# Will this change to a Trainium2 kernel pass its check?

The kernel runs 3 model parts in a row (t5enc, olmod, granited) on the 8 cores of one Trainium2 chip. It is written with Tile and Bass and kept as a source tree under src/, which a build step joins into one file. The check builds it, runs it in the instruction-level simulator with the race detector on, and compares the outputs with a reference. The source before the change passes.

## The change

~~~diff
--- a/src/common/exchange.py
+++ b/src/common/exchange.py
@@ -3,7 +3,6 @@
 from src.common.types import CORES, ENG, GROUPS
 SLOTS = "R p f -> S p R f"
 STACK = "R p f -> S (R p) f"
-SCATTER = "R p (S f) -> S p R f"
 RING = 48
 def halves(t, n, first=0):
     return lambda half: t[first + n * half : first + n * (half + 1)]
@@ -33,10 +32,6 @@
         sem = self._sem()
         inc = self.cc.remote_dma_broadcast_einops(every, mine, remote_sem=sem, repeat=pattern)
         self.cc.wait_inc(sem, inc, acquire=[every])
-    def scatter(self, every, mine, pattern=SCATTER):
-        sem = self._sem()
-        inc = self.cc.remote_dma_broadcast_einops(every, mine, remote_sem=sem, rearrange=pattern)
-        self.cc.wait_inc(sem, inc, acquire=[every])
     def _send(self, arm, sem, targets, rows):
         transfers = []
         for pa, engine, source, target in targets:
@@ -44,13 +39,16 @@
             form = bass.DmaForm("packet", rows=rows)
             transfers.append(bass.RemoteDMATransfer(dma_engine_mask=1 << engine, pieces=[([bass.Src(source)], [to])], forms=[form]))
         self.cc.remote_dma_fused(transfers)
-    def gather_pairs(self, every, source, target, rows=32):
+    def pairs(self, every, source, target, rows=32):
         sem = self._sem()
         for arm in self.tc.SwitchCoreId([ENG.Pool], n=128):
             mine = rank_of(arm)
-            sends = [(pa, e, source(h), target(mine, h)) for pa, engines in peers_of(arm) for h, e in enumerate(engines)]
+            peers = enumerate(peers_of(arm))
+            sends = [(pa, e, source(peer, h), target(mine, h)) for peer, (pa, engines) in peers for h, e in enumerate(engines)]
             self._send(arm, sem, sends, rows)
         self.cc.wait_inc(sem, 2 * CORES, acquire=[every[:]])
+    def gather_pairs(self, every, source, target, rows=32):
+        self.pairs(every, lambda peer, half: source(half), target, rows)
     def to_rank0(self, target, mine, every=None):
         if self.parts == 0:
             self.far = self._sem()
--- a/src/common/handover.py
+++ b/src/common/handover.py
@@ -1,13 +1,19 @@
 import concourse.bass as bass
-from src.common.types import D, I32
+from src.common.types import I32, OWN
 def columns_to_rows(exchange, rows, mine):
     exchange.gather(rows[:], mine[: rows.shape[0], :])
-def halves_to_rows(nc, rows, halves, n):
-    half = D // 2
-    flat = halves[:].rearrange("p r n -> p (r n)")
-    nc.vector.tensor_copy(rows[:n, :half], flat[:n])
-    nc.scalar.copy(rows[:n, half:], flat[64 : 64 + n])
-def copy_own(nc, out, every, width):
-    pid = nc.gpsimd.partition_id()
+def halves_to_columns(nc, ps, halves, n, ident):
+    flat, chunks = halves[:].rearrange("p r n -> p (r n)"), ps.shape[1]
+    for c in range(chunks):
+        for first in (0, 64):
+            rows = slice(first, first + n)
+            nc.tensor.transpose(ps[first : first + 64, c, :], flat[rows, c::chunks], ident[rows, rows])
+def own_of_halves(nc, out, halves, pid):
+    flat, n = halves[:].rearrange("p r n -> p (r n)"), out.shape[0]
+    nc.gpsimd.tensor_copy(out.bitcast(I32), flat[:n, bass.ds((pid % 4) * OWN, OWN)].bitcast(I32))
+def select_half(nc, out, ident, pid):
+    rows, n = out.shape
+    nc.gpsimd.tensor_copy(out, ident[:rows, bass.ds((pid // 4) * 64, n)])
+def copy_own(nc, out, every, width, pid):
     nc.gpsimd.tensor_copy(out.bitcast(I32), every[:, bass.ds(pid * width, width)].bitcast(I32))
 
--- a/src/common/program.py
+++ b/src/common/program.py
@@ -9,6 +9,11 @@
         self.exchange = Exchange(tc)
         self.sems = {}
         self.const = {}
+        self.pid = None
+    def index(self):
+        if self.pid is None:
+            self.pid = self.nc.gpsimd.partition_id()
+        return self.pid
     def sem(self, name):
         if name not in self.sems:
             self.sems[name] = self.tc.alloc_semaphore(name)
--- a/src/granited/config.py
+++ b/src/granited/config.py
@@ -6,7 +6,6 @@
 E = 64
 HID = 512
 KT_PITCH = 130
-ROWS = BATCH + 2 * LAYERS
 EPS = 1e-5
 START, FIRST = 4, 12
 BATCHES = (2, 3, 3, 3, 2, 3, 3, 2, 0, 0, 0, 0)
--- a/src/granited/consts.py
+++ b/src/granited/consts.py
@@ -1,4 +1,5 @@
 from src.common.consts import filled, rotation, rows_to_columns
+from src.common.transpose import columns, transposes
 from src.common.types import BF16, D, F32, P
 from src.granited.config import BATCH, E, EPS, KCH, KT_PITCH, LAYERS
 def build_constants(k):
@@ -44,6 +45,11 @@
     v.tensor_copy(k.rot_q0[0:64], full[0:64])
     k.nc.scalar.copy(k.rot_q1[64:128], full[64:128])
     v.tensor_scalar_mul(k.rot_k[0:64], full[0:64], 8.0)
+def transpose_gains(k):
+    ps = k.ps("mm", [P, KCH, 2 * LAYERS], BF16)
+    transposes(k.nc, ps, columns(k.gain_rows, KCH), k.const["ident"])
+    k.gains = k.sb("gains", [P, KCH, 2 * LAYERS], BF16)
+    k.nc.vector.tensor_copy(k.gains[:], ps[:])
 def gain_tile(k, name, layer):
     t = k.sb("gain_" + name, [P, KCH, BATCH], BF16)
     row = layer + (LAYERS if name == "g_m" else 0)
--- a/src/granited/inputs.py
+++ b/src/granited/inputs.py
@@ -1,6 +1,6 @@
 from src.common.stream import Load, LoadList, by_chunk, by_partition
 from src.common.types import BF16, OWN, P
-from src.granited.config import BATCH, BATCHES, E, HID, KCH, LAYERS, ROWS
+from src.granited.config import BATCHES, E, HID, KCH, LAYERS
 def load_list(k):
     k.w, units = {}, []
     for l in range(LAYERS):
@@ -35,11 +35,10 @@
     t = _tile(k, ("wd", l, a), "wd", [KCH, OWN], 2 * (l % 2) + a)
     return [Load(t, k.ins["w_down"][l].rearrange("(a p c) n -> a p c n", a=2, c=KCH)[a])]
 def load_small(k):
-    k.rows = k.sb("rows", [ROWS, KCH * P], BF16)
+    k.gain_rows = k.sb("gain_rows", [2 * LAYERS, KCH * P], BF16)
     k.angles = k.sb("angles", [1, 2, 32], BF16)
     loads = [Load(k.angles, k.ins[name][:, :], part=k.angles[:, i, :]) for i, name in enumerate(("cos", "sin"))]
     for i, name in enumerate(("g_a", "g_m")):
-        first = BATCH + LAYERS * i
-        loads.append(Load(k.rows, k.ins[name][:, :], part=k.rows[first : first + LAYERS, :]))
+        loads.append(Load(k.gain_rows, k.ins[name][:, :], part=k.gain_rows[LAYERS * i : LAYERS * (i + 1), :]))
     k.stream.small("granited_rows", loads, k.nc.scalar)
 
--- a/src/granited/keys.py
+++ b/src/granited/keys.py
@@ -3,10 +3,10 @@
 from src.common.types import BF16, P
 from src.granited.config import E, KCH
 ALL_BLOCKS = [(t, h) for t in range(2) for h in range(2)]
-def key_blocks(k, kc, blocks):
+def key_blocks(k, kc, blocks, ring="kt"):
     nc, kt = k.nc, k.kt
     copied = ["copied_dve", "copied_act"]
-    banks = [k.ps("kt", [P, 8, P], BF16) for _ in range(min(2, len(blocks)))]
+    banks = [k.ps(ring, [P, 8, P], BF16) for _ in range(min(2, len(blocks)))]
     out = []
     with Pipeline(k, "key_blocks") as pipe:
         pipe.done("turned", kc, k.const["ident"])
--- a/src/granited/plan.py
+++ b/src/granited/plan.py
@@ -9,7 +9,10 @@
     "wv": place(G.at + 2048, 2048),
     "vc": place(G.at + 4096, 8192),
     "wkv": place(M.at + 8192, 4096),
-    "rows": place(M.at + 8192, 4096),
+    "gain_rows": place(M.at + 8192, 4096),
+    "gains": place(H.end - 192, 192),
+    "gain_g_a": place(H.end - 1216, 1024),
+    "own_half": place(H.end - 1280, 64),
     "wgu": places(16384, L.at, F.at, A.at, A.at + 16384),
     "wd": places(8192, F.at + 16384, M.at, C.at, C.at + 8192),
 }
@@ -19,12 +22,12 @@
     [Q.whole, (B.at + 16384, B.end)],
     {
         "kt": 2 * BATCH * KT_PITCH, "rot_q0": 256, "rot_q1": 256, "rot_k": 256, "mask": 64, "ones_d": 256, "eps": 32, "angles": 128,
-        "keep": 256, "swap": 256, "cos_sin": 32, "rot_full": 256, "rep_m": 256, "gains": 192, "xt_in": 1024, "x_own": 512,
-        "angles_wide": 512, "gain_g_a": 1024,
+        "keep": 256, "swap": 256, "cos_sin": 32, "rot_full": 256, "rep_m": 256, "xt_in": 1024, "x_own": 512,
+        "angles_wide": 512,
     },
 )
 PLACES |= pack(
-    [J.whole, S.whole, E.whole, H.whole],
+    [J.whole, S.whole, E.whole, (H.at, H.end - 1280)],
     {
         "ptx": 4352, "gain_g_m": 1024, "xr": (256, 2), "qx": 2112, "xg": 1024, "qkv": 192, "vrep": 256, "p": 512, "vxp": 256,
         "mixn": 128, "hz": 512, "th": 512, "zu": 512, "hid": 256, "last": 128, "mix_send": (256, 2), "x_send": (128, 2),
@@ -35,6 +38,7 @@
 BANKS = {
     "s": (0,),
     "kt": (2, 3),
+    "first": (5, 6),
     "mm": (4, 5, 6),
     "small": (7,),
 }
--- a/src/granited/residual.py
+++ b/src/granited/residual.py
@@ -1,25 +1,24 @@
 from src.common.exchange import halves
-from src.common.handover import copy_own
+from src.common.handover import halves_to_columns, own_of_halves
+from src.common.matmul import accumulate
 from src.common.transpose import columns, transposes
 from src.common.types import ALU, BF16, F32, OWN, P
-from src.granited.config import BATCH, KCH, LAYERS, ROWS
-def transpose_input(k):
-    nc = k.nc
-    ps = k.ps("mm", [P, KCH, ROWS], BF16)
-    transposes(nc, ps, columns(k.rows, KCH), k.const["ident"])
-    k.gains = k.sb("gains", [P, KCH, 2 * LAYERS], BF16)
-    nc.vector.tensor_copy(k.gains[:], ps[:, :, BATCH:ROWS])
+from src.granited.config import BATCH, KCH
+def transpose_input(k, halves):
+    ps = k.ps("mm", [P, KCH, BATCH], BF16)
+    halves_to_columns(k.nc, ps, halves, BATCH, k.const["ident"])
     xt = k.sb("xt_in", [P, KCH, BATCH], BF16)
-    nc.vector.tensor_copy(xt[:], ps[:, :, 0:BATCH])
+    k.nc.vector.tensor_copy(xt[:], ps[:])
     return xt
-def own_slice(k):
-    own = k.sb("x_own", [BATCH, OWN], BF16)
-    copy_own(k.nc, own[:], k.rows[0:BATCH, :], OWN)
+def own_slice(k, halves):
+    own = k.sb("x_own", [64 + BATCH, OWN], BF16)
+    own_of_halves(k.nc, own[:], halves, k.program.index())
     return own
 def transpose_own(k, own):
     nc = k.nc
-    ps = k.ps("mm", [P, 2, BATCH], BF16)
-    transposes(nc, ps, columns(own, 2), k.const["ident"])
+    ps = k.ps("mm", [P, 2, BATCH], F32)
+    for part, cols in enumerate(columns(own, 2)):
+        accumulate(nc, ps[:, part, :], [(cols, k.own_half[:])])
     xr = k.sb("xr", [P, 2, BATCH], F32)
     nc.vector.tensor_copy(xr[:], ps[:])
     return xr
--- a/src/granited/stages.py
+++ b/src/granited/stages.py
@@ -1,7 +1,8 @@
+from src.common.handover import select_half
 from src.common.types import ACT, BF16, CORES, D, P
 from src.granited.attention import new_values, project, rotate, scores, softmax, transpose_weights, weighted_values
 from src.granited.config import BATCH, KCH, LAYERS
-from src.granited.consts import build_constants, build_patterns, build_rotations, gain_tile, zero_backgrounds
+from src.granited.consts import build_constants, build_patterns, build_rotations, gain_tile, transpose_gains, zero_backgrounds
 from src.granited.inputs import load_small
 from src.granited.keys import ALL_BLOCKS, join_kv, key_blocks
 from src.granited.mlp import down, gather_hidden, hidden
@@ -14,6 +15,17 @@
     build_patterns(k)
     zero_backgrounds(k, ("rot_q0", [P]), ("rot_q1", [P]), ("rot_k", [P]))
     build_rotations(k)
+    transpose_gains(k)
+    k.first_gain = gain_tile(k, "g_a", 0)
+    k.own_half = k.sb("own_half", [64 + BATCH, BATCH], BF16)
+    select_half(k.nc, k.own_half[:], k.const["ident"], k.program.index())
+def while_scattered(k):
+    k.first_wkv = join_kv(k, k.w["wk", 0], k.w["wv", 0])
+    key_blocks(k, k.w["kc", 0], ALL_BLOCKS[:2], "first")
+    zero_backgrounds(k, ("qx", [BATCH * 32 + 32]))
+def while_gathered(k):
+    zero_backgrounds(k, ("ptx", [4, 16 * 32 + 32]))
+    key_blocks(k, k.w["kc", 0], ALL_BLOCKS[2:], "first")
 def open_layers(k):
     k.landing = {}
     for name, shape in (("mg", [CORES, 2 * BATCH]), ("xm", [KCH, BATCH]), ("hg", [2, KCH * BATCH]), ("xa", [KCH, BATCH])):
@@ -21,22 +33,18 @@
             k.landing[name, l] = k.sb(name, [P, *shape], BF16)
     k.landing["out", 0] = k.sb("out", [BATCH, D], BF16)
     k.exchange.open(list(k.landing.values()), sends=4 * LAYERS)
-def run(k):
+def run(k, halves):
     w = k.w
     k.nc.scalar.preload_act_table(ACT.Sqrt)
-    zero_backgrounds(k, ("qx", [BATCH * 32 + 32]), ("ptx", [4, 16 * 32 + 32]))
-    own = own_slice(k)
-    xt, xr = transpose_input(k), None
+    xt, xr = transpose_input(k, halves), None
+    own = own_slice(k, halves)
     for l in range(LAYERS):
         if l == LAYERS - 1:
             k.last()
-        gain = gain_tile(k, "g_a", l)
-        wkv = join_kv(k, w["wk", l], w["wv", l]) if l else None
+        gain = gain_tile(k, "g_a", l) if l else k.first_gain
+        wkv = join_kv(k, w["wk", l], w["wv", l]) if l else k.first_wkv
         mg, xm, hg = (k.landing[name, l % 2] for name in ("mg", "xm", "hg"))
         xg, parts = scaled_input(k, xt, gain, BATCH)
-        if l == 0:
-            key_blocks(k, w["kc", 0], ALL_BLOCKS)
-            wkv = join_kv(k, w["wk", 0], w["wv", 0])
         qkv, r = project(k, xg, parts, w["wq", l], wkv)
         rotate(k, qkv, r)
         s = scores(k)
--- a/src/olmod/config.py
+++ b/src/olmod/config.py
@@ -19,7 +19,7 @@
 NT = 4
 NR = NG // NT
 NEG = -(2.0**100)
-WARM_A, WARM_B, WARM_Z, WARM_X = 28, 27, 12, 3
+WARM_A, WARM_B, WARM_Z, WARM_X = 28, 27, 6, 3
 def input_shard_spec():
     cols, own, cache = (None, EVERY), (EVERY,), (None, EVERY, None, None)
     return {
--- a/src/olmod/plan.py
+++ b/src/olmod/plan.py
@@ -23,6 +23,7 @@
     "res": place(_VALUES[4], 2048),
     "sg": place(_VALUES[5], PAGE),
     "xn": place(J.at, PAGE),
+    "gains": place(S.end - 1024, 1024),
 }
 PLACES |= pack(
     [C.whole], {"ss_all": 384, "a_all": 4096, "b_all": 4160, "z_all": 4096, "d_all": 2080, "a_mine": 512, "b_mine": 544, "ss_m": 32}
@@ -35,12 +36,12 @@
     },
 )
 PLACES |= pack(
-    [O.whole, N.whole, E.whole, S.whole],
+    [O.whole, N.whole, E.whole, (S.at, S.end - 1024)],
     {
         "xt": 1536, "sq": 384, "ss_mine": 384, "qkg": 768, "vn": 512, "ss_row": 32, "ss_junk": 384, "scales": 32, "mx": 32, "m": 32,
         "nb": 32, "sums": 32, "den": 32, "diag_den": 384, "rden": 384, "mixt": 192, "e": 4352, "et": 3264, "mt_all": 1536,
         "x1t": 1536, "d_mine": 544, "ss_a": 32, "r_a": 32, "diag": 96, "ss_parts": 32, "hid": (1024, 2), "hidt": (384, 2),
-        "junk": (256, 2), "gains": 1024,
+        "junk": (256, 2),
     },
 )
 BANKS = {
--- a/src/olmod/stages.py
+++ b/src/olmod/stages.py
@@ -82,18 +82,20 @@
     down(k, range(3, FH))
     k.z_mine = k.sb("z_mine", [B, CORES * NL], BF16)
     finish_down(k)
-def finish(k):
-    ex = k.exchange
-    ex.scatter(k.z_all[:], k.z_mine[:])
+def finish(k, while_scattered, while_gathered):
+    ex, n = k.exchange, B // 2
+    part = lambda peer, half: halves(k.z_mine, n)(half)[:, NL * peer : NL * (peer + 1)]
+    ex.pairs(k.z_all, part, lambda rank, half: halves(k.z_all, n)(half)[:, rank, :], rows=n)
     first_residual_rows(k)
     ex.settle(k.ss_mine, k.a_mine, k.b_mine, k.z_mine)
+    while_scattered()
     warm_pe(k, WARM_Z, k.zeros, ring="tp")
     k.d_mine = k.sb("d_mine", [B, ROW], F32)
     packed = sum_partials(k)
-    n = B // 2
     place = lambda rank, half: halves(k.d_all, n, 64 * (rank // 4))(half)[:, rank % 4, :]
     ex.gather_pairs(k.d_all, halves(k.d_mine, n), place, rows=n)
     ex.close()
+    while_gathered()
     second_residual(k)
     return packed
 
--- a/src/schedule.py
+++ b/src/schedule.py
@@ -1,10 +1,10 @@
 from src.common.consts import build_shared
-from src.common.handover import columns_to_rows, halves_to_rows
+from src.common.handover import columns_to_rows
 from src.common.program import Layer, Program
 from src.granited import inputs as granited_inputs
 from src.granited import plan as granited_plan
 from src.granited import stages as granited
-from src.granited.config import BATCH, FIRST, START
+from src.granited.config import FIRST, START
 from src.olmod import consts as olmod_consts
 from src.olmod import inputs as olmod_inputs
 from src.olmod import output as olmod_output
@@ -36,7 +36,7 @@
     olmod.feed_forward(olmo)
     olmo_to_granite(olmo, gran)
     gran.last = lambda: t5enc_output.store_outputs(enc, enc.nc.sync)
-    granited.run(gran)
+    granited.run(gran, olmo.res)
     for layer in (enc, olmo, gran):
         layer.loads.close()
 def encoder_to_olmo(enc, olmo):
@@ -58,9 +58,8 @@
     olmod.alloc_sends(olmo)
     olmo.loads.take(8)
 def olmo_to_granite(olmo, gran):
-    packed = olmod.finish(olmo)
+    packed = olmod.finish(olmo, lambda: granited.while_scattered(gran), lambda: granited.while_gathered(gran))
     gran.loads.take(FIRST - START, behind=packed)
     granited.open_layers(gran)
-    halves_to_rows(gran.nc, gran.rows, olmo.res, BATCH)
     olmod_output.store(olmo, olmo.nc.scalar)
 
--- a/src/t5enc/inputs.py
+++ b/src/t5enc/inputs.py
@@ -62,5 +62,5 @@
     return [Load(k.wd, src[:, a : a + 2, :], part=dst[:, a : a + 2, :]) for a in range(0, CORES, 2)]
 def copy_own_columns(k):
     k.xsl = k.sb("xsl", [P, TT, DC], BF16)
-    copy_own(k.nc, k.xsl[:].rearrange("p t d -> p (t d)"), k.xraw[:].rearrange("p c t d -> p (c t d)"), TT * DC)
+    copy_own(k.nc, k.xsl[:].rearrange("p t d -> p (t d)"), k.xraw[:].rearrange("p c t d -> p (c t d)"), TT * DC, k.program.index())
 
~~~

## Review

The diff moves olmod gains to S.end - 1024, granited tiles to H.end, and calls key_blocks earlier, inside olmod finish. Starting from the hunk in src/olmod/plan.py: which regions do its tiles hold?

~~~text
$ cat -n src/olmod/plan.py | sed -n '1,62p'
1	from src.common.arena import pack, place, places
2	from src.common.spans import A, B, C, D, E, F, G, H, I, J, K, L, M, N, O, Q, S
3	from src.olmod.config import NG
4	PAGE = 4096
5	def _pages(span):
6	    return [span.at + PAGE * g for g in range(span.size // PAGE)]
7	_KEYS = _pages(L) + _pages(D) + _pages(F)
8	_VALUES = _pages(G)[:1] + _pages(B) + _pages(G)[1:] + _pages(K)[:4]
9	assert len(_KEYS) == len(_VALUES) == NG
10	PLACES = {
11	    "wqkv": place(K.at, 8192, 3),
12	    "k": places(PAGE, *_KEYS),
13	    "v": places(PAGE, *_VALUES),
14	    "kt": place(A.at, PAGE, 6),
15	    "wo": place(I.at, 8192),
16	    "z_mine": place(I.at + PAGE, PAGE),
17	    "gate": places(8192, _KEYS[0], _KEYS[4], _KEYS[8], K.at + 16384),
18	    "up": places(8192, _KEYS[2], _KEYS[6], _KEYS[10], M.at),
19	    "down": place(A.at, 8192, 3),
20	    "down_f": place(_VALUES[1], PAGE),
21	    "down_q": place(_VALUES[2], 2048, 2),
22	    "x1n": place(_VALUES[3], PAGE),
23	    "res": place(_VALUES[4], 2048),
24	    "sg": place(_VALUES[5], PAGE),
25	    "xn": place(J.at, PAGE),
26	}
27	PLACES |= pack(
28	    [C.whole], {"ss_all": 384, "a_all": 4096, "b_all": 4160, "z_all": 4096, "d_all": 2080, "a_mine": 512, "b_mine": 544, "ss_m": 32}
29	)
30	PLACES |= pack(
31	    [(J.at + PAGE, J.end), Q.whole, H.whole],
32	    {
33	        "zeros": 1024, "ident_f": 512, "ones_f": 512, "row_b": 1536, "row_g": 1024, "kt_new": 3072, "v_new": 3072,
34	        "mask_b": 1280, "qm": 768, "rot": 512, "perm_f": 384, "perm": 192, "mask_a": 64, "eps": 32, "cols": 32,
35	    },
36	)
37	PLACES |= pack(
38	    [O.whole, N.whole, E.whole, S.whole],
39	    {
40	        "xt": 1536, "sq": 384, "ss_mine": 384, "qkg": 768, "vn": 512, "ss_row": 32, "ss_junk": 384, "scales": 32, "mx": 32, "m": 32,
41	        "nb": 32, "sums": 32, "den": 32, "diag_den": 384, "rden": 384, "mixt": 192, "e": 4352, "et": 3264, "mt_all": 1536,
42	        "x1t": 1536, "d_mine": 544, "ss_a": 32, "r_a": 32, "diag": 96, "ss_parts": 32, "hid": (1024, 2), "hidt": (384, 2),
43	        "junk": (256, 2), "gains": 1024,
44	    },
45	)
46	BANKS = {
47	    "tp": (7, 5, 6),
48	    "b": (0, 1, 2, 3, 4),
49	}
~~~

The olmod small tiles are packed over J, Q, H and over O, N, E, S; the printed lines name the spans but not their addresses, so sharing is undecided. Line 2 imports the spans from src/common/spans.py: what are their addresses, and do any spans overlap?

~~~text
$ cat -n src/common/spans.py | sed -n '1,60p'
1	from dataclasses import dataclass
2	@dataclass(frozen=True)
3	class Span:
4	    at: int
5	    size: int
6	    @property
7	    def end(self):
8	        return self.at + self.size
9	    @property
10	    def whole(self):
11	        return self.at, self.end
12	_NEXT = [0]
13	def _span(size):
14	    at = _NEXT[0]
15	    _NEXT[0] += size
16	    return Span(at, size)
17	A = _span(24576)
18	B = _span(20480)
19	C = _span(16384)
20	D = _span(8192)
21	E = _span(4096)
22	F = _span(24576)
23	G = _span(12288)
24	H = _span(3072)
25	I = _span(8192)
26	J = _span(6144)
27	K = _span(24576)
28	L = _span(16384)
29	M = _span(12288)
30	N = _span(8192)
31	O = _span(6144)
32	Q = _span(10752)
33	S = _span(5984)
34	SHARED = _span(512)
35	SBUF_BYTES = 212832
36	assert _NEXT[0] == SBUF_BYTES, _NEXT
~~~

The olmod plan fixes its tiles by span, and the diff adds fixed places for granited at H.end and a new ring on banks 5 and 6. From the hunk in src/granited/plan.py: which granited tiles lie in Q, B, J, S, E and H, and at what sizes?

~~~text
$ cat -n src/granited/plan.py | sed -n '1,45p'
1	from src.common.arena import pack, place, places
2	from src.common.spans import A, B, C, D, E, F, G, H, I, J, K, L, M, N, O, Q, S
3	from src.granited.config import BATCH, KT_PITCH
4	PLACES = {
5	    "kc": places(8192, K.at, I.at),
6	    "wq": places(8192, K.at + 8192, D.at),
7	    "wo": places(8192, K.at + 16384, B.at + 8192),
8	    "wk": place(G.at, 2048),
9	    "wv": place(G.at + 2048, 2048),
10	    "vc": place(G.at + 4096, 8192),
11	    "wkv": place(M.at + 8192, 4096),
12	    "rows": place(M.at + 8192, 4096),
13	    "wgu": places(16384, L.at, F.at, A.at, A.at + 16384),
14	    "wd": places(8192, F.at + 16384, M.at, C.at, C.at + 8192),
15	}
16	assert A.end == B.at
17	PLACES |= pack([(N.at, O.end)], {"mg": (1024, 2), "xm": (1024, 2), "hg": (2048, 2), "xa": (1024, 2), "out": 4096})
18	PLACES |= pack(
19	    [Q.whole, (B.at + 16384, B.end)],
20	    {
21	        "kt": 2 * BATCH * KT_PITCH, "rot_q0": 256, "rot_q1": 256, "rot_k": 256, "mask": 64, "ones_d": 256, "eps": 32, "angles": 128,
22	        "keep": 256, "swap": 256, "cos_sin": 32, "rot_full": 256, "rep_m": 256, "gains": 192, "xt_in": 1024, "x_own": 512,
23	        "angles_wide": 512, "gain_g_a": 1024,
24	    },
25	)
26	PLACES |= pack(
27	    [J.whole, S.whole, E.whole, H.whole],
28	    {
29	        "ptx": 4352, "gain_g_m": 1024, "xr": (256, 2), "qx": 2112, "xg": 1024, "qkv": 192, "vrep": 256, "p": 512, "vxp": 256,
30	        "mixn": 128, "hz": 512, "th": 512, "zu": 512, "hid": 256, "last": 128, "mix_send": (256, 2), "x_send": (128, 2),
31	        "h_send": (256, 2), "fin": 512, "diag": (128, 2), "dsum": (32, 2), "hi": (64, 2), "lo": (64, 2), "root": (128, 2),
32	        "rstd": (128, 2), "bias": (32, 2), "sums": (32, 2), "pn": (32, 2), "tot": (32, 2), "rinv": (32, 2), "pr": (32, 2), "hr": (32, 2),
33	    },
34	)
35	BANKS = {
36	    "s": (0,),
37	    "kt": (2, 3),
38	    "mm": (4, 5, 6),
39	    "small": (7,),
40	}
~~~

The diff changes finish in src/olmod/stages.py so that granited work is issued between the exchange of z_mine and second_residual. From that hunk: what do the earlier stages and the surrounding code leave live at that point?

~~~text
$ cat -n src/olmod/stages.py | sed -n '45,105p'
45	            project_v(k)
46	        if g % NT == NT - 1:
47	            k.loads.take()
48	        if g % NT == 0 and g:
49	            scores(k, g // NT - 1, kt)
50	    row_scales(k)
51	    scores(k, NR - 1, kt)
52	    k.loads.take(2)
53	    softmax(k)
54	    transpose_weights(k)
55	    for g in range(NG):
56	        weighted_values(k, g)
57	        if g == 3:
58	            denominators(k)
59	    k.loads.take()
60	    mix_to_rows(k)
61	    k.exchange.gather(k.a_all[:], k.a_mine[:])
62	def feed_forward(k):
63	    ex = k.exchange
64	    build_gains(k)
65	    warm_pe(k, WARM_A, k.zeros, ring="tp")
66	    output_projection(k)
67	    ex.gather(k.b_all[:], k.b_mine[:])
68	    residual_on_pe(k)
69	    warm_pe(k, WARM_B, k.zeros, ring="tp")
70	    warm_pe(k, WARM_X, k.zeros, k.b_all[:].bitcast(BF16)[:, 0, :8], ring="tp")
71	    first_residual(k)
72	    k.nc.scalar.preload_act_table_set("silu_and_others")
73	    gate_up(k, 0, range(DC))
74	    silu_product(k, 0)
75	    gate_up(k, 1, range(DC // 2))
76	    transpose_hidden(k, 0)
77	    gate_up(k, 1, range(DC // 2, DC))
78	    silu_product(k, 1)
79	    k.nc.scalar.preload_act_table_set("natural_log_exp_and_others")
80	    down(k, range(3))
81	    transpose_hidden(k, 1)
82	    down(k, range(3, FH))
83	    k.z_mine = k.sb("z_mine", [B, CORES * NL], BF16)
84	    finish_down(k)
85	def finish(k):
86	    ex = k.exchange
87	    ex.scatter(k.z_all[:], k.z_mine[:])
88	    first_residual_rows(k)
89	    ex.settle(k.ss_mine, k.a_mine, k.b_mine, k.z_mine)
90	    warm_pe(k, WARM_Z, k.zeros, ring="tp")
91	    k.d_mine = k.sb("d_mine", [B, ROW], F32)
92	    packed = sum_partials(k)
93	    n = B // 2
94	    place = lambda rank, half: halves(k.d_all, n, 64 * (rank // 4))(half)[:, rank % 4, :]
95	    ex.gather_pairs(k.d_all, halves(k.d_mine, n), place, rows=n)
96	    ex.close()
97	    second_residual(k)
98	    return packed
~~~

The spans are laid end to end; no two overlap, and H.end - 1280 is H.at + 1792. The olmod packing over H and S is decided by pack, imported in both plans from src/common/arena.py, whose rule no line shows yet. How do pack and place assign and reserve offsets?

~~~text
$ grep -rnE . src/common/arena.py
1:import math
2:from dataclasses import dataclass
3:import concourse.bass as bass
4:from src.common.spans import SHARED
5:from src.common.types import P, size_of
6:BANK_BYTES = 2048
7:BANKS = 8
8:@dataclass(frozen=True)
9:class Place:
10:    slots: tuple
11:    size: int
12:def place(at, size, slots=1):
13:    return Place(tuple(at + i * size for i in range(slots)), size)
14:def places(size, *at):
15:    return Place(at, size)
16:def pack(spans, sizes):
17:    spans, out = [list(s) for s in spans], {}
18:    for name, size in sizes.items():
19:        size, slots = size if isinstance(size, tuple) else (size, 1)
20:        size = -(-size // 32) * 32
21:        span = next((s for s in spans if s[1] - s[0] >= size * slots), None)
22:        assert span, f"no room for {name} ({size} x {slots}): {spans}"
23:        out[name] = place(span[0], size, slots)
24:        span[0] += size * slots
25:    return out
26:class Arena:
27:    def __init__(self, tc, stack):
28:        self.sbuf = stack.enter_context(tc.tile_pool(name="arena", bufs=1))
29:        self.psum = stack.enter_context(tc.tile_pool(name="banks", bufs=1, space=bass.MemoryType.PSUM))
30:        self.made = 0
31:    def _label(self, name):
32:        self.made += 1
33:        return f"{name}_{self.made}"
34:    def sbuf_tile(self, name, shape, dtype, at):
35:        label = self._label(name)
36:        return self.sbuf.tile(shape, dtype, name=label, tag=label, offset=at)
37:    def psum_tile(self, name, shape, dtype, bank):
38:        label = self._label(name)
39:        return self.psum.tile(shape, dtype, name=label, tag=label, offset=bank * BANK_BYTES)
40:class Plan:
(60 lines in all)
~~~

The printed olmod finish sends and settles z_mine before warm_pe, which reads zeros, and then calls sum_partials; the diff writes granited tiles in between. From the hunk in src/granited/stages.py: which granited tiles are allocated, in what order, before and during run?

~~~text
$ cat -n src/granited/stages.py | sed -n '1,62p'
1	from src.common.types import ACT, BF16, CORES, D, P
2	from src.granited.attention import new_values, project, rotate, scores, softmax, transpose_weights, weighted_values
3	from src.granited.config import BATCH, KCH, LAYERS
4	from src.granited.consts import build_constants, build_patterns, build_rotations, gain_tile, zero_backgrounds
5	from src.granited.inputs import load_small
6	from src.granited.keys import ALL_BLOCKS, join_kv, key_blocks
7	from src.granited.mlp import down, gather_hidden, hidden
8	from src.granited.norm import scaled_input
9	from src.granited.oproj import gather_mix, project_out
10	from src.granited.residual import add_and_gather, finish, own_slice, transpose_input, transpose_own
11	def prepare(k):
12	    load_small(k)
13	    build_constants(k)
14	    build_patterns(k)
15	    zero_backgrounds(k, ("rot_q0", [P]), ("rot_q1", [P]), ("rot_k", [P]))
16	    build_rotations(k)
17	def open_layers(k):
18	    k.landing = {}
19	    for name, shape in (("mg", [CORES, 2 * BATCH]), ("xm", [KCH, BATCH]), ("hg", [2, KCH * BATCH]), ("xa", [KCH, BATCH])):
20	        for l in range(2):
21	            k.landing[name, l] = k.sb(name, [P, *shape], BF16)
22	    k.landing["out", 0] = k.sb("out", [BATCH, D], BF16)
23	    k.exchange.open(list(k.landing.values()), sends=4 * LAYERS)
24	def run(k):
25	    w = k.w
26	    k.nc.scalar.preload_act_table(ACT.Sqrt)
27	    zero_backgrounds(k, ("qx", [BATCH * 32 + 32]), ("ptx", [4, 16 * 32 + 32]))
28	    own = own_slice(k)
29	    xt, xr = transpose_input(k), None
30	    for l in range(LAYERS):
31	        if l == LAYERS - 1:
32	            k.last()
33	        gain = gain_tile(k, "g_a", l)
34	        wkv = join_kv(k, w["wk", l], w["wv", l]) if l else None
35	        mg, xm, hg = (k.landing[name, l % 2] for name in ("mg", "xm", "hg"))
36	        xg, parts = scaled_input(k, xt, gain, BATCH)
37	        if l == 0:
38	            key_blocks(k, w["kc", 0], ALL_BLOCKS)
39	            wkv = join_kv(k, w["wk", 0], w["wv", 0])
40	        qkv, r = project(k, xg, parts, w["wq", l], wkv)
41	        rotate(k, qkv, r)
42	        s = scores(k)
43	        vx = new_values(k, qkv, r)
44	        p, pn, sums = softmax(k, s)
45	        transpose_weights(k, p)
46	        gather_mix(k, weighted_values(k, w["vc", l], pn, sums, vx), mg)
47	        if l == 0:
48	            xr = transpose_own(k, own)
49	        gain = gain_tile(k, "g_m", l)
50	        ps, last = project_out(k, mg, w["wo", l])
51	        k.loads.batch(last)
52	        xr = add_and_gather(k, ps, xr, xm)
53	        gather_hidden(k, hidden(k, xm, gain, [w["wgu", l, half] for half in range(2)]), hg)
54	        if l + 1 < LAYERS:
55	            key_blocks(k, w["kc", l + 1], ALL_BLOCKS[:2])
56	        ps, last = down(k, hg, [w["wd", l, a] for a in range(2)])
57	        k.loads.batch(last)
58	        if l + 1 < LAYERS:
59	            xt = k.landing["xa", l % 2]
60	            xr = add_and_gather(k, ps, xr, xt)
61	            key_blocks(k, w["kc", l + 1], ALL_BLOCKS[2:])
62	        else:
~~~

The olmod finish calls sum_partials, first_residual_rows and second_residual, whose bodies are not printed. From these names in the diff hunk of src/olmod/stages.py: where is sum_partials defined, and which lines read z_all, z_mine and gains?

~~~text
$ grep -rnE 'def |zeros|z_all|z_mine|"res"|k\.res|gains|row_b|row_g|"hid"|d_all|k\.ps\(' src/olmod/mlp.py
8:def gate_up(k, half, chunks):
10:        k.ps_gu = [k.ps("b", [P, HC], F32) for _ in range(2)]
15:def silu_product(k, half):
18:def transpose_hidden(k, half):
19:    tp = k.ps("tp", [P, FH, B], BF16)
22:def down_block(k, half, f, q):
26:def down(k, blocks):
28:        k.ps_z = [[k.ps("b", [P, 512], F32) for q in range(2)] for n in range(2)]
32:def finish_down(k):
35:        pipe.done("packed", k.z_mine, *k.ps_z[0], *k.ps_z[1])
46:                pipe.signal(copy(k.z_mine[:, at : at + 512], k.ps_z[n][q][64 * n : 64 * n + B, :]), "packed")
47:def sum_partials(k):
51:        pipe.done("added", k.z_all, k.const["ident"])
52:        pipe.done("sum_packed", k.d_mine, k.gains, *k.junk, *tiles)
53:        parts = [[(k.const["ident"][:B, :B], k.z_all[:, r, P * n : P * (n + 1)]) for n in range(2)] for r in range(CORES)]
61:            square, scale = pack_half(k, n, ps, k.gains[:, 1, :], k.d_mine)
~~~

First fit in src/common/arena.py lines 16-25 puts the 2048 bytes of hid at S.at, so gains stood at S.at + 2048 before; granited qx (2112 bytes) starts at S.at and would have met it. The grep put sum_partials at src/olmod/mlp.py line 47: when are z_mine, z_all, gains and junk done there?

~~~text
$ cat -n src/olmod/mlp.py | sed -n '15,68p'
15	def silu_product(k, half):
16	    ps = k.ps_gu[half]
17	    gated(k.nc, k.hid[half][:], ps[:B, :], ps[64 : 64 + B, :], ACT.Silu, [k.sg[:, half, :]])
18	def transpose_hidden(k, half):
19	    tp = k.ps("tp", [P, FH, B], BF16)
20	    transposes(k.nc, tp, columns(k.hid[half], FH), k.const["ident"])
21	    copier(k.nc, 1 - half)[1](k.hidt[half][:], tp[:])
22	def down_block(k, half, f, q):
23	    accs = [k.ps_z[n][q][64 * n : 64 * n + B, :] for n in range(2)]
24	    step = [(k.hidt[half][:, f, :], k.wd[half][f][n][q]) for n in range(2)]
25	    return side_by_side(k.nc, accs, [step], start=half == f == 0, stop=half == 1 and f == FH - 1)
26	def down(k, blocks):
27	    if blocks[0] == 0:
28	        k.ps_z = [[k.ps("b", [P, 512], F32) for q in range(2)] for n in range(2)]
29	    for f in blocks:
30	        for q in range(2):
31	            down_block(k, 0, f, q)
32	def finish_down(k):
33	    with Pipeline(k, "finish_down") as pipe:
34	        pipe.done("summed", k.hidt[1], *k.wd_tiles[1])
35	        pipe.done("packed", k.z_mine, *k.ps_z[0], *k.ps_z[1])
36	        for f in range(FH):
37	            for q in range(2):
38	                last = down_block(k, 1, f, q)
39	                if f == FH - 1:
40	                    pipe.signal(last, "summed")
41	        for n in range(2):
42	            engine, copy = copier(k.nc, n)
43	            for q in range(2):
44	                pipe.wait(engine, "summed", q + 1)
45	                at = 1024 * n + 512 * q
46	                pipe.signal(copy(k.z_mine[:, at : at + 512], k.ps_z[n][q][64 * n : 64 * n + B, :]), "packed")
47	def sum_partials(k):
48	    nc = k.nc
49	    tiles, ps = column_halves(k)
50	    with Pipeline(k, "sum_partials") as pipe:
51	        pipe.done("added", k.z_all, k.const["ident"])
52	        pipe.done("sum_packed", k.d_mine, k.gains, *k.junk, *tiles)
53	        parts = [[(k.const["ident"][:B, :B], k.z_all[:, r, P * n : P * (n + 1)]) for n in range(2)] for r in range(CORES)]
54	        pipe.signal(side_by_side(nc, ps, parts), "added")
55	        pipe.wait(nc.scalar, "added")
56	        pipe.wait(nc.vector, "added")
57	        for n in range(2):
58	            if n:
59	                pipe.wait(nc.scalar, "scaled")
60	                pipe.wait(nc.vector, "squared")
61	            square, scale = pack_half(k, n, ps, k.gains[:, 1, :], k.d_mine)
62	            pipe.signal(square, "sum_packed" if n else "squared")
63	            pipe.signal(scale, "sum_packed" if n else "scaled")
64	    return pipe.section
~~~

The diff makes the layer-0 key_blocks run in olmod finish, with banks from ring first. From the hunk in src/granited/keys.py: which engines does key_blocks use, how does it wait for its copies, and what does it release when two blocks are given?

~~~text
$ cat -n src/granited/keys.py | sed -n '1,50p'
1	from src.common.pipeline import Pipeline
2	from src.common.transpose import copier, transposes
3	from src.common.types import BF16, P
4	from src.granited.config import E, KCH
5	ALL_BLOCKS = [(t, h) for t in range(2) for h in range(2)]
6	def key_blocks(k, kc, blocks):
7	    nc, kt = k.nc, k.kt
8	    copied = ["copied_dve", "copied_act"]
9	    banks = [k.ps("kt", [P, 8, P], BF16) for _ in range(min(2, len(blocks)))]
10	    out = []
11	    with Pipeline(k, "key_blocks") as pipe:
12	        pipe.done("turned", kc, k.const["ident"])
13	        for h in range(2):
14	            pipe.done(copied[h], kt, *banks)
15	        for i, (t, h) in enumerate(blocks):
16	            ps = banks[i % 2]
17	            if i >= 2:
18	                pipe.wait(nc.tensor, *out[i - 2])
19	            first = [2 * (8 * t + j) + h for j in range(8)]
20	            turned = transposes(nc, ps, [kc[:, P * s : P * s + P] for s in first], k.const["ident"])
21	            pipe.signal(turned, "turned")
22	            dst = kt[:, :, 64 * h : 64 * h + 64].rearrange("p b (q u) -> p b q u", q=4)[:, :, :, 8 * t : 8 * t + 8]
23	            engine, copy = copier(nc, h)
24	            pipe.wait(engine, "turned")
25	            out.append((copied[h], pipe.signal(copy(dst, ps[:].rearrange("p u (b q) -> p b q u", q=4)), copied[h])))
26	def join_kv(k, wk, wv):
27	    t = k.sb("wkv", [P, KCH, 2 * E], BF16)
28	    k.nc.scalar.copy(t[:, :, 0:E], wk[:])
29	    k.nc.gpsimd.tensor_copy(t[:, :, E:], wv[:])
30	    return t
~~~

The tile sequence is moved from run into finish, and whether granite loads of kc, wk and wv have been issued by then is not shown. From the hunk in src/schedule.py: in what order are prepare, the loads and the olmod stages called?

~~~text
$ cat -n src/schedule.py | sed -n '1,70p'
1	from src.common.consts import build_shared
2	from src.common.handover import columns_to_rows, halves_to_rows
3	from src.common.program import Layer, Program
4	from src.granited import inputs as granited_inputs
5	from src.granited import plan as granited_plan
6	from src.granited import stages as granited
7	from src.granited.config import BATCH, FIRST, START
8	from src.olmod import consts as olmod_consts
9	from src.olmod import inputs as olmod_inputs
10	from src.olmod import output as olmod_output
11	from src.olmod import plan as olmod_plan
12	from src.olmod import stages as olmod
13	from src.t5enc import inputs as t5enc_inputs
14	from src.t5enc import output as t5enc_output
15	from src.t5enc import plan as t5enc_plan
16	from src.t5enc import stages as t5enc
17	from src.t5enc.config import DOWN_PARTS
18	def run(tc, stack, ins, outs):
19	    program = Program(tc, stack)
20	    enc = Layer(program, "t5enc", t5enc_plan.PLACES, t5enc_plan.BANKS, ins, outs[0])
21	    olmo = Layer(program, "olmod", olmod_plan.PLACES, olmod_plan.BANKS, ins, outs[1])
22	    gran = Layer(program, "granited", granited_plan.PLACES, granited_plan.BANKS, ins, outs[2])
23	    enc.loads, olmo.loads, gran.loads = t5enc_inputs.load_list(enc), olmod_inputs.load_list(olmo), granited_inputs.load_list(gran)
24	    stack.enter_context(tc.manual_schedule())
25	    build_shared(program)
26	    t5enc.start(enc)
27	    t5enc.open_attention(enc)
28	    t5enc.attend(enc)
29	    t5enc.feed_forward(enc)
30	    encoder_to_olmo(enc, olmo)
31	    olmod.project(olmo)
32	    olmo.loads.until("mlp")
33	    olmod.attend(olmo)
34	    granited.prepare(gran)
35	    gran.loads.take(START)
36	    olmod.feed_forward(olmo)
37	    olmo_to_granite(olmo, gran)
38	    gran.last = lambda: t5enc_output.store_outputs(enc, enc.nc.sync)
39	    granited.run(gran)
40	    for layer in (enc, olmo, gran):
41	        layer.loads.close()
42	def encoder_to_olmo(enc, olmo):
43	    olmod.alloc_landing(olmo)
44	    t5enc_output.open_outputs(enc, olmo.landing)
45	    for n in range(len(DOWN_PARTS)):
46	        t5enc_output.down_part(enc, n)
47	        if n == 0:
48	            columns_to_rows(enc.exchange, olmo.xn, enc.yown[0])
49	            olmo.loads.take(7, behind=enc.down_done[n])
50	        t5enc_output.send_output(enc, n)
51	        if n == 1:
52	            olmod_inputs.load_rows(olmo)
53	            olmod_consts.build_constants(olmo)
54	        if n == 2:
55	            olmo.loads.take(7)
56	            olmod_consts.build_attention_constants(olmo)
57	    enc.nc.scalar.preload_act_table_set("natural_log_exp_and_others")
58	    olmod.alloc_sends(olmo)
59	    olmo.loads.take(8)
60	def olmo_to_granite(olmo, gran):
61	    packed = olmod.finish(olmo)
62	    gran.loads.take(FIRST - START, behind=packed)
63	    granited.open_layers(gran)
64	    halves_to_rows(gran.nc, gran.rows, olmo.res, BATCH)
65	    olmod_output.store(olmo, olmo.nc.scalar)
~~~

sum_partials ends z_all, gains and junk; schedule.py runs prepare before feed_forward and passes olmo.res on at line 64, but does not show how res is written. Hazards: rows 32-63 of res unwritten though own_of_halves reads them; peer index differing from destination rank; kt or ptx over live row_b, row_g, zeros; shared banks 5 and 6. From these names: who writes res and d_all, who reads zeros, and where is peers_of?

~~~text
$ grep -rnE 'k\.res\b|d_all|k\.x1n|k\.zeros|"zeros"|row_g|row_b|def (column_halves|second_residual|first_residual_rows|peers_of|rank_of|columns|zero_backgrounds)|k\.kt = |return \[.*(engines|peer)' src
src/olmod/stages.py:21:    k.d_all = k.sb("d_all", [ROWS2, 4, ROW], F32)
src/olmod/stages.py:22:    k.nc.gpsimd.memset(k.d_all[:], 0.0)
src/olmod/stages.py:25:    k.landing = [k.xn, k.ss_all, k.a_all, k.b_all, k.z_all, k.d_all]
src/olmod/stages.py:65:    warm_pe(k, WARM_A, k.zeros, ring="tp")
src/olmod/stages.py:69:    warm_pe(k, WARM_B, k.zeros, ring="tp")
src/olmod/stages.py:70:    warm_pe(k, WARM_X, k.zeros, k.b_all[:].bitcast(BF16)[:, 0, :8], ring="tp")
src/olmod/stages.py:90:    warm_pe(k, WARM_Z, k.zeros, ring="tp")
src/olmod/stages.py:94:    place = lambda rank, half: halves(k.d_all, n, 64 * (rank // 4))(half)[:, rank % 4, :]
src/olmod/stages.py:95:    ex.gather_pairs(k.d_all, halves(k.d_mine, n), place, rows=n)
src/olmod/output.py:4:def second_residual(k):
src/olmod/output.py:8:        sum_squares(k, parts[:, n : n + 1], k.d_all[64 * n : 64 * n + B])
src/olmod/output.py:12:    nc.vector.scalar_tensor_tensor(k.res[:ROWS2], values(k.d_all), k.ss_m[:], k.x1n[:ROWS2], ALU.mult, ALU.add)
src/olmod/output.py:15:        rows = k.res[64 * n : 64 * n + B].rearrange("b r n -> b (r n)")
src/olmod/inputs.py:24:    k.row_b = k.sb("row_b", [1, 6, P], BF16)
src/olmod/inputs.py:25:    k.row_g = k.sb("row_g", [1, 2, NL], BF16)
src/olmod/inputs.py:28:        moves += [Load(k.row_b, k.ins[name][:, :], part=k.row_b[:, i, 64 * h : 64 * h + 64]) for h in range(2)]
src/olmod/inputs.py:30:        moves.append(Load(k.row_b, k.ins[name][:].rearrange("(o h e) -> o h e", o=1, h=HL), part=k.row_b[:, i : i + 2, :]))
src/olmod/inputs.py:31:    moves += [Load(k.row_g, row(k.ins[name]), part=k.row_g[:, i, :]) for i, name in enumerate(("g_a2", "g_m2"))]
src/olmod/inputs.py:60:    k.x1n = k.sb("x1n", [P, 4, NL], F32)
src/olmod/inputs.py:61:    k.res = k.sb("res", [P, 4, NL], BF16)
src/olmod/rows.py:10:def column_halves(k):
src/olmod/consts.py:9:    k.zeros = filled(k, "zeros", [P, 512], BF16, 0.0)
src/olmod/consts.py:15:    rows_to_all(nc, flat(ps), flat(k.row_g), k.const["ones"])
src/olmod/consts.py:20:    nc.vector.tensor_scalar(k.row_b[:, 1, 64:128], k.row_b[:, 1, 64:128], -1.0, None, ALU.mult)
src/olmod/consts.py:22:    rows_to_columns(nc, ps, [k.row_b[:, i, :] for i in range(6)], k.const["ones"][0:1, 0:1])
src/olmod/plan.py:28:    [C.whole], {"ss_all": 384, "a_all": 4096, "b_all": 4160, "z_all": 4096, "d_all": 2080, "a_mine": 512, "b_mine": 544, "ss_m": 32}
src/olmod/plan.py:33:        "zeros": 1024, "ident_f": 512, "ones_f": 512, "row_b": 1536, "row_g": 1024, "kt_new": 3072, "v_new": 3072,
src/olmod/oproj.py:39:def first_residual_rows(k):
src/olmod/oproj.py:40:    k.nc.gpsimd.memset(k.x1n[32:64], 0.0)
src/olmod/oproj.py:44:        k.nc.vector.scalar_tensor_tensor(k.x1n[64 * n : 64 * n + B], y, k.r_a[:], x, ALU.mult, ALU.add)
src/common/transpose.py:1:def columns(rows, n, which=None):
src/common/handover.py:3:def columns_to_rows(exchange, rows, mine):
src/common/peers.py:12:def rank_of(arm):
src/common/peers.py:14:def peers_of(arm):
src/granited/consts.py:14:    k.kt = k.sb("kt", [P, BATCH, KT_PITCH], BF16)
src/granited/consts.py:15:def zero_backgrounds(k, *shapes):
~~~

The grep showed d_all cleared whole at src/olmod/stages.py line 22, x1n rows 32-63 cleared at oproj.py line 40, and res[:ROWS2] written at output.py line 12; zeros has no reader after stages.py line 90. Two points decide: does ss_m hold finite values for rows 32-63, and does the order of peers_of in src/common/peers.py equal destination rank?

~~~text
$ grep -rnE 'ss_m\b|parts\[:, n|ss_parts|ROWS2|\barm\b|\brank\b|peers|\bpa\b|\bPHYS|_TO_RANK|RANKS|return \[\(|sum_squares|DMA_ENG|EPS.*k\.(ss|r)_' src
src/olmod/stages.py:13:from src.olmod.rows import ROW, ROWS2
src/olmod/stages.py:21:    k.d_all = k.sb("d_all", [ROWS2, 4, ROW], F32)
src/olmod/stages.py:23:    k.ss_m = k.sb("ss_m", [ROWS2, 1], F32)
src/olmod/stages.py:24:    k.nc.gpsimd.memset(k.ss_m[:], 1.0)
src/olmod/stages.py:94:    place = lambda rank, half: halves(k.d_all, n, 64 * (rank // 4))(half)[:, rank % 4, :]
src/olmod/output.py:3:from src.olmod.rows import ROWS2, inverse_rms, sum_squares, values
src/olmod/output.py:6:    parts = k.sb("ss_parts", [B, 2], F32)
src/olmod/output.py:8:        sum_squares(k, parts[:, n : n + 1], k.d_all[64 * n : 64 * n + B])
src/olmod/output.py:10:        nc.vector.tensor_tensor(k.ss_m[64 * n : 64 * n + B], parts[:, 0:1], parts[:, 1:2], ALU.add)
src/olmod/output.py:11:    inverse_rms(k, k.ss_m[:], k.ss_m[:])
src/olmod/output.py:12:    nc.vector.scalar_tensor_tensor(k.res[:ROWS2], values(k.d_all), k.ss_m[:], k.x1n[:ROWS2], ALU.mult, ALU.add)
src/olmod/rows.py:5:ROWS2 = 64 + B
src/olmod/rows.py:8:def sum_squares(k, out, rows):
src/olmod/plan.py:28:    [C.whole], {"ss_all": 384, "a_all": 4096, "b_all": 4160, "z_all": 4096, "d_all": 2080, "a_mine": 512, "b_mine": 544, "ss_m": 32}
src/olmod/plan.py:42:        "x1t": 1536, "d_mine": 544, "ss_a": 32, "r_a": 32, "diag": 96, "ss_parts": 32, "hid": (1024, 2), "hidt": (384, 2),
src/olmod/oproj.py:5:from src.olmod.rows import column_halves, inverse_rms, pack_half, sum_squares, values
src/olmod/oproj.py:27:    sum_squares(k, ss[:], k.b_all)
src/common/peers.py:9:            arm = ArmIdentity(index, n=128)
src/common/peers.py:10:            _PHYSICAL[arm.logical] = arm.pa
src/common/peers.py:12:def rank_of(arm):
src/common/peers.py:13:    return arm.logical % CORES
src/common/peers.py:14:def peers_of(arm):
src/common/peers.py:15:    first = arm.logical - rank_of(arm)
src/common/peers.py:16:    for rank in range(CORES):
src/common/peers.py:17:        pa = _physical(first + rank)
src/common/peers.py:18:        yield pa, _ENGINES_BY_XOR[pa.pnc ^ arm.pa.pnc]
src/common/exchange.py:2:from src.common.peers import FAR_ENGINES, peers_of, rank_of
src/common/exchange.py:40:    def _send(self, arm, sem, targets, rows):
src/common/exchange.py:42:        for pa, engine, source, target in targets:
src/common/exchange.py:43:            to = bass.Dst(target, rid=pa.rid, pnc=pa.pnc, write_sem=sem.sem)
src/common/exchange.py:49:        for arm in self.tc.SwitchCoreId([ENG.Pool], n=128):
src/common/exchange.py:50:            mine = rank_of(arm)
src/common/exchange.py:51:            sends = [(pa, e, source(h), target(mine, h)) for pa, engines in peers_of(arm) for h, e in enumerate(engines)]
src/common/exchange.py:52:            self._send(arm, sem, sends, rows)
src/common/exchange.py:60:        for arm in self.tc.SwitchCoreId([ENG.Pool], n=128):
src/common/exchange.py:61:            rank = rank_of(arm)
src/common/exchange.py:62:            if rank == 0:
src/common/exchange.py:66:            pa, _ = next(iter(peers_of(arm)))
src/common/exchange.py:67:            self._send(arm, self.far, [(pa, e, mine[cut, :], target(rank)[cut, :]) for e, cut in cuts], rows)
src/granited/mlp.py:36:    k.exchange.gather_pairs(hg, halves(send, 64), lambda rank, half: halves(hg, 16, 32 * (rank % 4))(half)[:, rank // 4, :])
(45 lines in all)
~~~

The last grep answered both questions: ss_m is set to 1.0 whole (src/olmod/stages.py line 24), and peers_of yields ranks in ascending order (src/common/peers.py lines 16-18). Left open are the body of settle, the order of the granited load list, and the release rule of overlapping tiles. Does the check pass?

## Verdict

1. The change sends z_mine by pairs, starts granited key blocks and backgrounds inside olmod finish, and reads res directly instead of through rows. 2. Destination: peers_of yields ranks in ascending order (peers.py 16-18), so the enumerated peer is the destination rank, and its columns NL*peer match the old scatter. 3. Bad read or NaN, the heaviest risk: own_of_halves reads rows 32-63 of res. d_all is cleared whole, ss_m is set to 1.0 (olmod/stages.py 22, 24), x1n rows 32-63 are cleared (oproj.py 40), and output.py 12 writes res[:ROWS2]. These rows are finite and own_half multiplies them by zero. 4. SBUF: first fit puts qx at S.at, 2112 bytes; gains now begins at S.at + 4960, so sum_partials still reads it safely. In H, olmod uses 1216 bytes and the new places begin at H.at + 1792. ptx shares 256 bytes with zeros, whose last reader, stages.py 90, is issued earlier. wkv starts at M.at + 8192, where the olmod up slot ends; gain_rows is there before it. 5. PSUM: ring first shares banks 5 and 6 with tp and mm; key_blocks signals its copies and marks the banks done (keys.py 12-14), likely enough for the next owner. 6. Open: whether settle covers the z_mine sends, whether the first four loads hold kc, wk and wv, and how overlapping tiles are released. Each is likely fine, so a pass is likely.

Forecast: passes.

## The check

~~~text
tile_stack_t5enc_olmod_granited.py: 49 modules, 2271 lines
Relative error of output 0 in the simulator: 3.908e-03
Relative error of output 1 in the simulator: 6.238e-03
Relative error of output 2 in the simulator: 7.130e-03
1 passed
~~~

## What the pass rests on

The verdict run passed, so the three open points held, though it does not show why. The choice that stands out is gains moved in src/olmod/plan.py away from S.at + 2048, because qx, 2112 bytes at S.at, is now zeroed before sum_partials reads gains. From the earlier grep, zero_backgrounds is at src/granited/consts.py line 15: which engine writes qx?

~~~text
$ cat -n src/granited/consts.py | sed -n '1,60p'
1	from src.common.consts import filled, rotation, rows_to_columns
2	from src.common.transpose import columns, transposes
3	from src.common.types import BF16, D, F32, P
4	from src.granited.config import BATCH, E, EPS, KCH, KT_PITCH, LAYERS
5	def build_constants(k):
6	    nc, ident = k.nc, k.const["ident"]
7	    k.mask = k.sb("mask", [P, BATCH], BF16)
8	    for q in range(4):
9	        rows = slice(32 * q, 32 * q + 32)
10	        nc.vector.tensor_copy(k.mask[rows, :], ident[rows, rows])
11	    k.ones_d = filled(k, "ones_d", [P, P], BF16, 1.0 / D)
12	    k.eps = filled(k, "eps", [P, 1], F32, EPS)
13	    k.rep_m = k.sb("rep_m", [P, 4, BATCH], BF16)
14	    nc.vector.tensor_copy(k.rep_m[:], k.mask[:].unsqueeze(1).to_broadcast([P, 4, BATCH]))
15	    k.kt = k.sb("kt", [P, BATCH, KT_PITCH], BF16)
16	def zero_backgrounds(k, *shapes):
17	    for name, shape in shapes:
18	        t = k.sb(name, [P, *shape], BF16)
19	        setattr(k, name, t)
20	        k.nc.scalar.memzero(t[:])
21	def build_patterns(k):
22	    v, ident = k.nc.vector, k.const["ident"]
23	    keep = k.keep = k.sb("keep", [P, 2, E], BF16)
24	    for head in range(2):
25	        rows = slice(64 * head, 64 * head + 64)
26	        v.tensor_copy(keep[rows], ident[rows, rows].unsqueeze(1).to_broadcast([64, 2, E]))
27	    swap = k.swap = filled(k, "swap", [P, 2, 2, 32], BF16, 0.0)
28	    for q in range(4):
29	        rows = slice(32 * q, 32 * q + 32)
30	        v.tensor_copy(swap[rows, :, 1 - q % 2, :], ident[rows, rows].unsqueeze(1).to_broadcast([32, 2, 32]))
31	def build_rotations(k):
32	    v = k.nc.vector
33	    wide = k.sb("angles_wide", [1, 2, 4, 32], BF16)
34	    v.tensor_copy(wide[:], k.angles[:].unsqueeze(2).to_broadcast([1, 2, 4, 32]))
35	    turn = k.ps("small", [P, 2], F32)
36	    rows_to_columns(k.nc, turn, [wide[:, i].rearrange("o q n -> o (q n)") for i in range(2)], k.const["ones"][0:1, 0:1])
37	    cs = k.sb("cos_sin", [P, 2], F32)
38	    v.tensor_scalar_mul(cs[:], turn[:], 0.125)
39	    for q in (1, 3):
40	        rows = slice(32 * q, 32 * q + 32)
41	        v.tensor_scalar_mul(cs[rows, 1:2], cs[rows, 1:2], -1.0)
42	    full = k.sb("rot_full", [P, P], BF16)
43	    swap = k.swap[:].rearrange("p a b c -> p (a b c)")
44	    rotation(k.nc, full[:], k.keep[:].rearrange("p a b -> p (a b)"), [(slice(0, P), swap)], cs[:, 0:1], cs[:, 1:2])
45	    v.tensor_copy(k.rot_q0[0:64], full[0:64])
46	    k.nc.scalar.copy(k.rot_q1[64:128], full[64:128])
47	    v.tensor_scalar_mul(k.rot_k[0:64], full[0:64], 8.0)
48	def transpose_gains(k):
49	    ps = k.ps("mm", [P, KCH, 2 * LAYERS], BF16)
50	    transposes(k.nc, ps, columns(k.gain_rows, KCH), k.const["ident"])
51	    k.gains = k.sb("gains", [P, KCH, 2 * LAYERS], BF16)
52	    k.nc.vector.tensor_copy(k.gains[:], ps[:])
53	def gain_tile(k, name, layer):
54	    t = k.sb("gain_" + name, [P, KCH, BATCH], BF16)
55	    row = layer + (LAYERS if name == "g_m" else 0)
56	    k.nc.gpsimd.tensor_copy(t[:], k.gains[:, :, row : row + 1].to_broadcast([P, KCH, BATCH]))
57	    return t
~~~

The plan lines leave open what Tile does when a tile is made over one that still has readers to come; src/common/arena.py line 36 passes offset to the pool tile. In lib/concourse/tile.py, where do offset, overlap and release appear?

~~~text
$ grep -rnE 'overlap|waiting for tile slot|implicit.*release|release.*(overlap|implicit|previous)|offset: ' lib/concourse/tile.py
(library or docs, not printed)
~~~

The writer of qx in zero_backgrounds is nc.scalar.memzero (src/granited/consts.py line 20). The overlap grep in lib/concourse/tile.py pointed to lines 78, 596, 2147 and 2149, which do not show what a new tile at an occupied offset does. Which lib lines state a slot and release rule?

~~~text
$ grep -rnE 'tile slot|release.*(tile|slot)|(tile|slot).*release|bad read|offset.*(tile|pool)|stale' lib/concourse
(library or docs, not printed)
~~~

The grep in lib/concourse pointed to tile_scheduler_rust.pyi line 25, in a comment that names a slot wait, a byte wait and a releaser; so a new tile likely waits for the old one's release. Putting gains back at S.at + 2048: how does the kernel come out?

The place of gains at S.end - 1024 (S.at + 4960) keeps it clear of qx, which first fit puts at S.at with 2112 bytes. while_scattered makes and zeroes qx on scalar before sum_partials reads gains at src/olmod/mlp.py line 61. At S.at + 2048, the old place after the 2048 bytes of hid, the two share 64 bytes: qx needs the release of gains, and the last readers of gains stand behind qx in program order. The scheduler should find that nothing can start.

~~~diff
--- a/src/olmod/plan.py
+++ b/src/olmod/plan.py
@@ -23,7 +23,7 @@
     "res": place(_VALUES[4], 2048),
     "sg": place(_VALUES[5], PAGE),
     "xn": place(J.at, PAGE),
-    "gains": place(S.end - 1024, 1024),
+    "gains": place(S.at + 2048, 1024),
 }
 PLACES |= pack(
     [C.whole], {"ss_all": 384, "a_all": 4096, "b_all": 4160, "z_all": 4096, "d_all": 2080, "a_mine": 512, "b_mine": 544, "ss_m": 32}
~~~

A deadlock at the build is likely: the tile qx should wait for the release of the olmod gains, whose readers in sum_partials come later in the fixed order, so Tile's scheduler should stop and the simulator should not start.

~~~text
tile_stack_t5enc_olmod_granited.py: 49 modules, 2271 lines
E   concourse.bass_interp.DeadlockException: Deadlock detected!
E   Tile granited_qx_576_4664 (needed by I-4665, InstActivation from src/granited/consts.py:20) is waiting for a slot of tag 'granited_qx_576' (without tag= or offset=, a tile's tag is its name) of pool 'arena' (bufs=1); live tiles on the bytes of that tag's free slots: olmod_gains_549_4194.
E   If tiles on the same bytes must be live at the same time, give one of them other bytes, for example with offset= or a larger ring window.
Core 0 deadlocked waiting for tile slot granited_qx_576_4664 (space=SB, bytes=270336, tag=Some("granited_qx_576_arena_95")) in I-4665
(cores stuck: [0]; every core's waits and its program are in check.log)
1 failed
~~~

## Why

The changed kernel passed, with while_scattered creating qx before sum_partials reads the olmod gains. First fit in src/granited/plan.py puts qx, 2112 bytes, at S.at; src/olmod/plan.py now puts gains at S.end - 1024, clear of it. With gains back at S.at + 2048, and nothing else altered, Tile's scheduler stopped at the build: qx, needed by the memzero at src/granited/consts.py line 20, waited for its slot while gains was live on its bytes. That run isolates this placement alone; the z_mine pairs, rows 32-63 of res and the ring first on banks 5 and 6 were not isolated. Sharing 64 bytes held in the source before the change, where qx was created after the last read of gains; with qx created before that read, shared bytes failed and separate bytes held.

Read before the verdict: src/olmod/plan.py:1-62, src/common/spans.py:1-60, src/granited/plan.py:1-45, src/olmod/stages.py:45-105, src/granited/stages.py:1-62, src/olmod/mlp.py:15-68, src/granited/keys.py:1-50, src/schedule.py:1-70.
